# Will this change to a Trainium2 kernel pass its check?

The kernel runs 3 model parts in a row (falcon, hunyuan, whisper) on the 8 cores of one Trainium2 chip. It is written with Tile and Bass and kept as a source tree under src/, which a build step joins into one file. The check builds it, runs it in the instruction-level simulator with the race detector on, and compares the outputs with a reference. The source before the change passes.

## The change

~~~diff
--- a/src/common/layout.py
+++ b/src/common/layout.py
@@ -49,17 +49,21 @@
     mean=(3,), var=(4,), gps=(6, 7, 6), bps=(5,), xps=(6, 7),
     up=(0, 1, 2, 3, 4, 5), dn=(0, 1, 2, 3, 4, 0, 1, 2, 3, 4, 0, 1, 2, 3, 4, 0, 1, 0),
 )
-WHISPER = dict(memT=R1, w_up=R0, w_down=R2, w_coO=R0 + 22528, w_coC=R0 + 25088)
+WHISPER = dict(
+    mem0=R3 + 9856, mem1=R3 + 12416, **{f"mem{f}": R2 + 2560 * (f - 2) for f in range(2, 6)},
+    **{f"turned{f}": R2 + 10240 + 2560 * f for f in range(6)},
+    w_up=R0, w_down=R2, w_coO=R0 + 22528, w_coC=R0 + 25088,
+)
 WHISPER_EARLY = [(E1, R2), (E2, E3), (R4 + 9280, R4 + 17856)]
-WHISPER_BESIDE = [(R3, E2), (R1 + 15360, R1 + 16896), (R5, R5 + 11072), (R4 + 17856, R0), (R0 + 31744, R5),
-                  (R1 + 25344, R3), (R0 + 16896, R0 + 22528)]
+WHISPER_BESIDE = [(R3, E2), (R1, R1 + 16896), (R5, R5 + 11072), (R4 + 17856, R0), (R0 + 31744, R5), (R1 + 25344, R3),
+                  (R0 + 16896, R0 + 22528)]
 WHISPER_BEHIND = [(R1 + 16896, R1 + 25344), (R0 + 26368, R0 + 31744), (R0 + 12800, R0 + 16896), (R4, R4 + 9280),
                   (R2 + 12800, R2 + 16896), (R2 + 19712, R1)]
 WHISPER_KEPT = WHISPER_BESIDE + WHISPER_BEHIND
 WHISPER_BANKS = dict(
     lnA=(5,), hT=(7, 5), b_qkv=(2,), xres=(3,), qk=(6,), v=(7,),
     qkT=(5,), qkcT=(7,), s=(6, 5, 7), sPT=(6,), smix=(5,),
-    memT=(0, 1), kv=(2, 3, 4), kv_late=(6, 7),
+    kv=(2, 3, 4), kv_late=(6, 7),
     x=(5, 6), gram=(7,),
     cqrows=(0,), cqgb=(5,), cq=(7,), cqT=(7,), cqcT=(5,),
     cs=(0, 3), PT=(0, 3, 1, 4), norm=(0,), co=(2,), coc=(5,),
@@ -80,6 +84,9 @@
     _apart("hunyuan's first weights beside falcon's down phase", down + FALCON_KEPT + first)
     x = [(FALCON["outbuf"], FALCON["outbuf"] + 24 * KB)]
     x.append((FALCON["outbuf"] + 24 * KB, FALCON["outbuf"] + 32 * KB))
+    turned = _of(WHISPER, mem0=2560, mem1=2560, mem2=10240, turned0=15360)
+    _apart("whisper's frames beside hunyuan's self-attention", x[1:] + turned + _of(
+        HUNYUAN, zn=4096, wmod2=5632, z=4224, w_o=30976, w_cq=30976, wckv=5632, qT=24640) + EARLY + HUNYUAN_KEPT)
     norm = _of(HUNYUAN, hT=16896, zn=4096, z=4224, wmod2=5632, w_o=30976, wckv=5632, qT=8288)
     first = [span for span in first if span[1] <= R2 + 29920]
     first = [span for span in first if span[0] >= R2 + 16896 or span[1] <= R2]
@@ -88,9 +95,8 @@
               recv=33792, cAll=16896, rall=3072, x2tok=2112)
     _apart("whisper's first weights beside hunyuan's ffn", ffn + HUNYUAN_KEPT + WHISPER_EARLY)
     down = _of(HUNYUAN, part=8448, w_down=16896, hid=9216, t4=5632, o=2112, recv=33792, x2tok=2112)
-    down += _of(WHISPER, memT=15360)
     _apart("whisper's first stages beside hunyuan's down projection", down + HUNYUAN_KEPT + WHISPER_EARLY + WHISPER_BESIDE)
-    late = _of(WHISPER, memT=15360, w_up=12800, w_down=12800, w_coO=2560, w_coC=1280)
+    late = _of(WHISPER, w_up=12800, w_down=12800, w_coO=2560, w_coC=1280)
     outg = (HUNYUAN["outg"], HUNYUAN["outg"] + 2816)
     _apart("whisper's x beside its own tiles", late + WHISPER_KEPT + WHISPER_EARLY + [outg])
 
--- a/src/common/planner.py
+++ b/src/common/planner.py
@@ -115,20 +115,18 @@
     for word in words.split():
         jobs[word[0]](*map(int, word[1:]))
 class Background:
-    def __init__(self, stream, units, clash, mark):
-        self.stream, self.units, self.clash, self.mark = stream, units, clash, mark
-        self.evacuate, self.pending = None, ""
+    def __init__(self, stream, units, mark):
+        self.stream, self.units, self.mark, self.evacuate = stream, units, mark, None
         self.loads = []
     def run(self, names, load=True):
         for name in names.split():
-            assert not self.clash(self.pending, name), (self.pending, name)
             after = self.units.pop(name)()
             self.settle()
-            self.evacuate, self.pending = after, name
+            self.evacuate = after
             if self.loads and load:
                 self.stream.behind([self.loads.pop(0)], self.mark())
     def settle(self):
         if self.evacuate:
             self.evacuate()
-        self.evacuate, self.pending = None, ""
+        self.evacuate = None
 
--- a/src/hunyuan/ahead.py
+++ b/src/hunyuan/ahead.py
@@ -17,7 +17,7 @@
     k.start()
     k.m01 = k.keep("mall22", [128, 8, 22])
     return [k.m01]
-def plan_ahead(k, f, loaded):
+def plan_ahead(k, f, loaded, turned_frames):
     op, send = f.plan.op, f.plan.send
     f.plan.add_banks("tp", len(k.memory.banks["tp"]))
     alloc_stats(k)
@@ -54,9 +54,11 @@
             first = op(f"{tag}.{n}", {pe: (us, emit)}, deps, 52.5 + 0.1 * t0, opens="tp", scope="h_" + tag)
             done = op(f"{tag}.{n}.out", {engine: (us_out, out)}, [first], 4, closes=[first], scope="h_" + tag)
             turned[t0 // 2].append(done)
-    plan_qkv(k, f, op, turned, bias)
+    projected = plan_qkv(k, f, op, turned, bias)
     settled = f.settle("settle_parts", "all", f.copied[3, 3], 9.0, 8.5)
-    plan_text_kv(k, op, plan_loads(k, f, turned[NT // 2 - 1], settled), settled)
+    text, last = plan_loads(k, f, turned[NT // 2 - 1], settled)
+    plan_text_kv(k, op, text, settled)
+    turned_frames.plan(f, lambda: k.bank("tp", [128, 5, 128], BF, name="memT"), last, projected)
 def plan_text_kv(k, op, loaded, settled):
     at = lambda name, engine, us, emit, deps, prio, **kw: op(
         f"h_text.{name}", {engine: (us, emit)}, deps, prio, scope="h_text", **kw)
@@ -96,7 +98,7 @@
         ("w_cq", 4.0, w_cq, [*turned, f.down_pe[3, 0]]),
     ):
         last = ops[name] = f.load("h_" + name, size, emit, [last, *free], prio=61)
-    return ops["text"]
+    return ops["text"], ops["own_rows"]
 def plan_qkv(k, f, op, turned, bias):
     def alloc():
         alloc_norm(k)
@@ -133,4 +135,5 @@
             b = op(f"h_{tag}", {"pe": (0.27, scores)}, [out[t] for t in (i, 3)], 58, opens="tp", scope="h_" + tag)
             most = lambda u=u, i=i, s=s: max_of(k, k.units[u], i, 0, keys, s)
             op(f"h_{tag}.dve", {"dve": (0.62, most)}, [b], 6, closes=[b], scope="h_" + tag)
+    return a
 
--- a/src/hunyuan/plan.py
+++ b/src/hunyuan/plan.py
@@ -23,7 +23,7 @@
 def take_rows(k, outbuf, stored):
     k.x = [outbuf[t // 2].view(D, 4 * (t % 2), 4) for t in range(NT)]
     k.x_stored = stored
-def to_self_attention(k):
+def to_self_attention(k, frames):
     nc = k.nc
     k.Kall = k.keep("Kall", [128, 8, 2, M_TXT], BF, "early")
     k.Vall = k.keep("Vall", [128, 8, 2, 2, E + 1], BF, "early")
@@ -36,13 +36,18 @@
         mod_matvec(k, k.wm2, k.cols[0:KT], part2[:])
         k.exchange.broadcast(k.m2[:], part2[:], repeat="R p t -> S p R t")
         text_share(k)
-    self_attention(k, second, lambda: turn_vectors(k))
-def load_w_co(k, store):
+    def last():
+        turn_vectors(k)
+        frames.both(2, 0, 1)
+    self_attention(k, second, last)
+    frames.store(0, 1)
+def load_w_co(k, store, frames):
     k.stream.after_arrival("w_co", [], k.mixg[1][:])
     store()
+    frames.store(2, 3, 4, 5)
     k.wco = square(k, "w_co", rows_apart)
     k.stream.section("w_co", [k.wco.loads()])
-def to_x1(k):
+def to_x1(k, frames):
     nc = k.nc
     nc.scalar.preload_act_table_set("natural_log_exp_and_others")
     k.xpT = k.keep("xpT", [128, KT, OWN])
@@ -53,7 +58,8 @@
     mod_finish(k, k.m2[:], k.modT[:, 0:KT], k.vecT[:, 0:KT])
     residual_base(k)
     turn_mix(k, 0)
-    warm_pe(k, 3, 7)
+    for n, (f, half) in enumerate([(2, 1)] + [(f, half) for f in (3, 4, 5) for half in range(2)]):
+        frames.both(f, half, 4 + n % 2)
     turn_mix(k, 1)
     for g in range(0, KT, 4):
         o_group(k, g)
--- a/src/schedule.py
+++ b/src/schedule.py
@@ -8,18 +8,20 @@
 from src.whisper import plan as whisper
 from src.whisper.context import Whisper
 from src.whisper.loads import load_first as load_whisper
+from src.whisper.turned import Turned
 def run(program):
     f, h, w = Falcon(program), Hunyuan(program), Whisper(program)
+    frames = Turned(w)
     falcon.up_to_gelu(f)
     def ahead(*args):
         hunyuan.take_rows(h, f.outbuf, f.out)
-        return plan_ahead(h, *args)
+        plan_ahead(h, *args, frames)
     falcon.down_and_out(f, lambda: receive(h), lambda: hunyuan.plan_first(h), ahead)
-    hunyuan.to_self_attention(h)
-    hunyuan.load_w_co(h, lambda: falcon.store_last(f))
-    hunyuan.to_x1(h)
+    hunyuan.to_self_attention(h, frames)
+    hunyuan.to_x1(h, frames)
+    hunyuan.load_w_co(h, lambda: falcon.store_last(f), frames)
     hunyuan.to_x2(h)
-    hunyuan.ffn_up(h, load_next=lambda: load_whisper(w))
+    hunyuan.ffn_up(h, load_next=lambda: load_whisper(w, frames.spill))
     tiles = [*hunyuan.down_tiles(h), *whisper.receive_tiles(w)]
     program.exchange.open(Block(tiles, 13 + 20))
     whisper.take_rows(w, h.outg[0])
--- a/src/whisper/background.py
+++ b/src/whisper/background.py
@@ -1,32 +1,22 @@
 from src.common.base import ALU, BF, F32, block
 from src.common.evacuate import ACT, DVE, copy, shift
 from src.common.planner import Background
-from src.common.tensor import turn
 from src.whisper.config import HF, NF, NK
 from src.whisper.vectors import vector_units
 def background(k):
-    clash = lambda pending, name: pending[:1] == "T" and name[0] not in "TD" and pending[1] == name[1]
-    return Background(k.stream, kv_units(k), clash, lambda: k.last)
+    return Background(k.stream, kv_units(k), lambda: k.last)
 def kv_units(k):
     nc = k.nc
-    k.memT = k.at("memT", [128, NK, HF], BF)
     k.kn = k.keep("kn", [128, 2 * HF], BF)
     k.vn = k.keep("vn", [128, NF, 320], BF)
     k.b_ckf = k.keep("b_ckf", [128, 3])
     k.kv = "kv"
-    def transpose(f, half):
-        def unit():
-            pt = k.bank("memT", [128, 5, 128], BF)
-            k.last = turn(nc, [(pt[:, a, :], k.mem[f][:, 5 * half + a :: NK]) for a in range(5)], k.ident)
-            dst = k.memT[:, 5 * half : 5 * half + 5, block(f)]
-            return lambda: copy(nc, (DVE, ACT)[half], dst, pt[:])
-        return unit
     def k_heads(f, n):
         cell = {}
         dst, bias = k.kn[:, block(NF * n + f)], k.b_ckf[:, n : n + 1]
         cols = slice(192 * n, 192 * n + 128)
         def multiply(half):
-            of_mem = lambda a: k.memT[:, a, block(f)]
+            of_mem = lambda a: k.memT[f][:, a, :]
             k.last = k.w_ck.stationary(nc, cell["ps"][:], of_mem, cols, range(5 * half, 5 * half + 5))
         def first():
             cell["ps"] = k.bank(k.kv, [128, 128], F32)
@@ -45,7 +35,7 @@
             for a in range(NK):
                 for b in range(2):
                     nc.tensor.matmul(
-                        ps[64 * b : 64 * b + 64, :], lhsT=k.w_ck.row(a)[:, 128:192], rhs=k.memT[:, a, block(f + b)],
+                        ps[64 * b : 64 * b + 64, :], lhsT=k.w_ck.row(a)[:, 128:192], rhs=k.memT[f + b][:, a, :],
                         start=a == 0, stop=a == NK - 1,
                     )
             def out():
@@ -58,10 +48,10 @@
         cell = {}
         def first():
             cell["ps"] = ps = k.bank(k.kv, [128, 320], F32)
-            k.last = k.w_cv.moving(nc, ps[:], lambda a: k.memT[:, a, block(f)], ts=range(0, 5))
+            k.last = k.w_cv.moving(nc, ps[:], lambda a: k.memT[f][:, a, :], ts=range(0, 5))
         def second():
             ps = cell["ps"]
-            k.last = k.w_cv.moving(nc, ps[:], lambda a: k.memT[:, a, block(f)], ts=range(5, NK))
+            k.last = k.w_cv.moving(nc, ps[:], lambda a: k.memT[f][:, a, :], ts=range(5, NK))
             return lambda: nc.vector.tensor_tensor(out=k.vn[:, f, :], in0=ps[:], in1=k.b_cvb[:], op=ALU.add)
         return [first, second]
     k_bias, norms, own, v_bias = vector_units(k)
@@ -69,7 +59,6 @@
     for f in range(NF):
         v = v_block(f)
         for n in range(2):
-            units[f"T{f}{n}"] = transpose(f, n)
             for part, unit in zip(("a", "b", ""), k_heads(f, n)):
                 units[f"K{f}{n}{part}"] = unit
             units[f"V{f}{n}"] = v[n]
--- a/src/whisper/loads.py
+++ b/src/whisper/loads.py
@@ -5,20 +5,19 @@
 from src.whisper.config import CW, D, NF, NK, NM, UP
 def weight(k, name, cols, per=None, n=NK, **how):
     return Weight(k, name, rows_along(k.ins[name][:, :], n), n, cols, per, **how)
-def load_first(k):
+def load_first(k, spill):
     ins, early = k.ins, "early"
     k.w_qkv = [weight(k, "w_" + n, CW, frame=early) for n in "qkv"]
     k.w_ck = weight(k, "w_ck", 320, 5, frame=early)
-    k.mem = [k.ahead(f"mem{f}", [128, D], BF) for f in range(NF)]
+    k.memT = [k.ahead(f"memT{f}", [128, NK, 128], BF) for f in range(NF)]
     k.w_cv = weight(k, "w_cv", 320, 5, frame=early)
     k.w_oO = k.ahead("w_oO", [128, NC, CW], BF)
     k.w_oC = k.ahead("w_oC", [128, 2, CW], BF)
     k.w_cq = weight(k, "w_cq", CW, frame=early)
-    memr = ins["mem"][:, :].rearrange("(f p) d -> p f d", p=128)
     wo = ins["w_o"][:, :].rearrange("(i r) c -> r i c", r=320)
     mid = ins["w_o"][:, :].rearrange("(i r) c -> i r c", r=320)[:, 128:192].rearrange("i (s q) c -> i s (q c)", q=2)
     def mem(*fs):
-        return [Load(k.mem[f], [(k.mem[f][:], memr[:, f])]) for f in fs]
+        return [Load(k.memT[f], [(k.memT[f][:], spill[f])]) for f in fs]
     w_o = [Load(k.w_oO, [(k.w_oO[:, 0::2], wo[0:128]), (k.w_oO[:, 1::2], wo[192:320])])]
     w_o += [Load(k.w_oC, [(k.w_oC[:].rearrange("p q c -> p (q c)"), mid)])]
     w_qkv = [w.load(0) for w in k.w_qkv]
@@ -27,7 +26,7 @@
     k.stream.section("whisper", [vectors(k), w_qkv, mem(0) + k.w_ck.loads(), mem(1, 2)])
 def load_rest(k):
     k.stream.section("whisper_rest", k.rest)
-    k.first += [tile[:] for tile in (k.w_oO, *k.mem[1:])]
+    k.first += [tile[:] for tile in (k.w_oO, *k.memT[1:])]
 def vectors(k):
     rows = [
         ("rowsA", D, ("g_a", "b_a")), ("rowsB", D, ("g_c", "b_c", "g_m", "b_m")),
--- a/src/whisper/plan.py
+++ b/src/whisper/plan.py
@@ -72,58 +72,58 @@
     swap_c(k)
     project_qkv(k, 2)
     self_transposes(k)
-    run("T00 T01")
+    run("k_bias K00")
     self_scores(k, 0)
     self_scores(k, 1)
     evacuate_v(k)
-    run("k_bias K00a K01a D50")
+    run("K01 D50")
     self_softmax(k, 0)
     self_softmax(k, 1)
     self_mix_transpose(k, (0, 1))
     self_mix(k, (0, 1))
     gather_mixO(k)
-    run("K00b D51")
+    run("D51 K10")
     self_transposes_c(k)
-    run("T10")
+    run("D52")
     self_scores(k, 2)
-    run("T11 D52")
+    run("K11 K20")
     self_softmax(k, 2)
-    run("K01b T20")
+    run("K21")
     self_mix_transpose(k, (2,))
     self_mix(k, (2,))
     gather_mixC(k)
     row_tables(k)
     late_constants(k)
-    run("K10 K11 T21")
+    run("M0 K30")
     down.finish(3)
     down.store(1, 2, 3)
-    run("M0 own K20")
+    run("own K31")
     k.res1 = residual(k, k.xb, 4, 0, "res1")
-    o_projection(k, lambda: run("K21 T30"), lambda: run("T31"))
+    o_projection(k, lambda: run("M2"), lambda: run("K40"))
 def to_cross_mix(k, down):
     bg, run, warm = k.bg, k.bg.run, lambda n, bank: keep_warm(k, n, bank)
-    run("norms K30")
+    run("norms K41")
     down.finish(4)
-    run("T40 K31")
+    run("K50")
     fold_cq(k)
     down.finish(5)
     down.store(4, 5)
     bg.loads += late_weights(k)
-    run("T41 M2")
+    run("K51")
     spread_cq(k)
-    run("K40")
+    run("M4")
     swap_k(k, 0, 4)
     down.settle()
-    run("T50 T51 K41")
+    run("v_bias V00")
     cross_q(k)
-    run("K50 K51 M4 v_bias", load=False)
+    run("V01", load=False)
     swap_cq(k)
     cross_q_tiles(k)
     bg.settle()
     swap_k(k, 4, 6)
     k.kv = "kv_late"
     k.res2 = residual(k, k.x1f, 5, 2, "res2", more=6)
-    run("V00 V01 V10 V11")
+    run("V10 V11")
     bg.settle()
     swap_v(k, 0, 2)
     cross_scores(k, 0)
--- /dev/null
+++ b/src/whisper/turned.py
@@ -0,0 +1,39 @@
+from src.common.base import BF
+from src.common.evacuate import ACT, DVE, copy
+from src.common.planner import Later
+from src.common.stream import Load
+from src.common.tensor import turn
+from src.whisper.config import D, NF, NK
+class Turned:
+    def __init__(self, k):
+        self.k, self.mem, self.out, self.banks = k, {}, {}, {}
+        self.spill = k.nc.dram_tensor("whisper_mem_turned", [NF, 128, NK, 128], BF)
+    def load(self, *fs):
+        k, rows = self.k, self.k.ins["mem"][:, :].rearrange("(f p) d -> p f d", p=128)
+        for f in fs:
+            self.mem[f] = k.at(f"mem{f}", [128, D], BF)
+        k.stream.section(f"mem{fs[0]}", [[Load(self.mem[f], [(self.mem[f][:], rows[:, f])])] for f in fs])
+    def turn(self, f, half, bank):
+        turn(self.k.nc, [(bank[:, a, :], self.mem[f][:, 5 * half + a :: NK]) for a in range(5)], self.k.ident)
+    def copy(self, f, half, bank):
+        if half == 0:
+            self.out[f] = self.k.at(f"turned{f}", [128, NK, 128], BF)
+        copy(self.k.nc, (DVE, ACT)[half], self.out[f][:, 5 * half : 5 * half + 5, :], bank[:])
+    def both(self, f, half, at):
+        bank = self.k.bank("memT", [128, 5, 128], BF, at=at)
+        self.turn(f, half, bank)
+        self.copy(f, half, bank)
+    def store(self, *fs):
+        with self.k.nc.named_scope("store_turned"):
+            for f in fs:
+                self.k.nc.sync.dma_start(self.spill[f], self.out[f][:])
+    def plan(self, f, bank, after, free):
+        first = f.load("mem01", 0.7, lambda: self.load(0, 1), [after], prio=61)
+        f.load("mem25", 1.4, lambda: self.load(2, 3, 4, 5), [free], prio=61)
+        for t, half in ((0, 0), (0, 1), (1, 0), (1, 1)):
+            ps, name, us = Later(bank), f"memT{t}{half}", (0.5, 0.7)[half]
+            emit = lambda t=t, half=half, ps=ps: self.turn(t, half, ps.open())
+            a = f.op(name, {"pe": (0.7, emit)}, [first, free], 70, opens="tp", scope=name)
+            out = lambda t=t, half=half, ps=ps: self.copy(t, half, ps)
+            f.op(name + ".out", {(DVE, ACT)[half]: (us, out)}, [a], 7, closes=[a], scope=name)
+
~~~

## Review

The diff moves whisper's frame turning ahead into hunyuan's phases, at hand-set offsets in src/common/layout.py. This look starts from that hunk: which offsets and lengths do the regions R0 to R5, E1 to E3 and the hunyuan tiles have, and which bytes do mem0 to mem5 and turned0 to turned5 then share with other tiles?

~~~text
$ cat -n src/common/layout.py | sed -n '1,80p'
1	KB = 1024
2	END = 207 * KB + 512
3	SHARED = (209920, END)
4	FALCON = dict(
5	    w_up0=0, w_up1=16 * KB,
6	    x_late=0,
7	    h_in=16 * KB,
8	    w_o=32 * KB,
9	    mix_in=48 * KB,
10	    outbuf=32 * KB,
11	    own=76 * KB,
12	    h2=64 * KB,
13	    x2=80 * KB,
14	    mix_src=88 * KB,
15	    x=92 * KB, xn=100 * KB, h=108 * KB, w_qkv=124 * KB, v=148 * KB, ka=153 * KB, qa=161 * KB, pt=169 * KB,
16	    mix=181 * KB, junk=182 * KB,
17	    w_up2=92 * KB, w_up3=108 * KB, w_down1=124 * KB, w_down2=140 * KB, recv=156 * KB, part=168 * KB,
18	    rest=181 * KB,
19	)
20	FALCON_KEPT = [(189 * KB, SHARED[0])]
21	FALCON_BANKS = dict(acc=(0, 1), s0=(2,), s1=(3,), st=(4,), pv=(6, 7))
22	R4 = 0
23	R0 = R4 + 24640
24	R5 = R0 + 32768
25	E1 = R5 + 13824
26	R2 = E1 + 21440
27	R1 = R2 + 34144
28	R3 = R1 + 30976
29	E2 = R3 + 16896
30	E3 = E2 + 23904
31	HUNYUAN = dict(
32	    wmod01=R2, bm01r=R2 + 11264, wqkv=R2 + 16896, bqkvr=R2 + 28512, cond=R2 + 29568, hrows=R2 + 29920,
33	    bqkv=R2 - 1056, sq=R2 - 1568, ss=R2 - 1184, hT=R2, zn=R2 + 30048, wmod2=R3, z=R3 + 5632,
34	    w_o=R1, w_cq=R0, w_co=R2, qT=R4, kT=R4 + 3072, V=R4 + 6144, pt=R4 + 8288, mix=R4 + 22112,
35	    memx=R0 + 8128, wckv=R5 + 8192,
36	    wmod345=R0, p=R4, cpt=R4 + 4096, mix2=R4 + 7168, mix2T=R4 + 9984, q2=R4 + 12096, x2b=R4 + 13632, csq=R4 + 15744,
37	    qc=R5, cT=R5 + 3072, x2rows=R5 + 5184, rall=R5 + 8000, x2tok=R5 + 11072, cAll=R3,
38	    w_up=R1, part=R1 + 16896, w_down=R0, gate=R0 + 16896, hid=R0 + 22528,
39	    t4=R4, o=R4 + 5632, xb=R4 + 7168, u3=R4 + 17856, recv=R2, outg=R2 + 16896,
40	)
41	EARLY = [(E1, R2 - 1568), (E2, E3)]
42	HUNYUAN_KEPT = [(E3, SHARED[0])]
43	HUNYUAN_BANKS = dict(
44	    condT=(5,), modps=(6, 7, 3), b01ps=(5,), bqkvps=(6,), turnh=(4,), turnv=(0,),
45	    tp=(4, 5, 6, 7),
46	    se=(0, 1, 2, 0, 1, 5), s=(0, 1), st=(2, 4), row=(7,), pv=(6,),
47	    xot=(1, 2), mxt=(3,), acc=(0, 1, 2),
48	    cacc=(0, 1), cs=(3, 4, 7, 3, 0, 1, 4, 7), css=(2,), ctp=(5,), cpv=(6,), m2t=(2,), coacc=(0, 1, 7),
49	    mean=(3,), var=(4,), gps=(6, 7, 6), bps=(5,), xps=(6, 7),
50	    up=(0, 1, 2, 3, 4, 5), dn=(0, 1, 2, 3, 4, 0, 1, 2, 3, 4, 0, 1, 2, 3, 4, 0, 1, 0),
51	)
52	WHISPER = dict(memT=R1, w_up=R0, w_down=R2, w_coO=R0 + 22528, w_coC=R0 + 25088)
53	WHISPER_EARLY = [(E1, R2), (E2, E3), (R4 + 9280, R4 + 17856)]
54	WHISPER_BESIDE = [(R3, E2), (R1 + 15360, R1 + 16896), (R5, R5 + 11072), (R4 + 17856, R0), (R0 + 31744, R5),
55	                  (R1 + 25344, R3), (R0 + 16896, R0 + 22528)]
56	WHISPER_BEHIND = [(R1 + 16896, R1 + 25344), (R0 + 26368, R0 + 31744), (R0 + 12800, R0 + 16896), (R4, R4 + 9280),
57	                  (R2 + 12800, R2 + 16896), (R2 + 19712, R1)]
58	WHISPER_KEPT = WHISPER_BESIDE + WHISPER_BEHIND
59	WHISPER_BANKS = dict(
60	    lnA=(5,), hT=(7, 5), b_qkv=(2,), xres=(3,), qk=(6,), v=(7,),
61	    qkT=(5,), qkcT=(7,), s=(6, 5, 7), sPT=(6,), smix=(5,),
62	    memT=(0, 1), kv=(2, 3, 4), kv_late=(6, 7),
63	    x=(5, 6), gram=(7,),
64	    cqrows=(0,), cqgb=(5,), cq=(7,), cqT=(7,), cqcT=(5,),
65	    cs=(0, 3), PT=(0, 3, 1, 4), norm=(0,), co=(2,), coc=(5,),
66	    upgb=(4,), x2t=(7,), up=(0, 1, 2, 3, 4), dn=(7, 5, 0), ln3=(6,), red=(4,),
67	)
68	def _apart(what, spans):
69	    spans = sorted(spans)
70	    for (_, end), (start, _) in zip(spans, spans[1:]):
71	        assert end <= start, (what, end, start)
72	def _of(places, **sizes):
73	    return [(places[key], places[key] + size) for key, size in sizes.items()]
74	def check():
75	    for kept in (FALCON_KEPT, HUNYUAN_KEPT + EARLY, WHISPER_KEPT + WHISPER_EARLY):
76	        _apart("spans of a layer", kept + [SHARED])
77	    down = _of(FALCON, w_up0=32 * KB, outbuf=32 * KB, h2=12 * KB, own=3 * KB, x2=8 * KB, w_down1=32 * KB,
78	               recv=24 * KB, rest=8 * KB)
79	    first = _of(HUNYUAN, wmod01=11264, bm01r=5632, wqkv=11616, bqkvr=1056, cond=352, hrows=192, bqkv=1056, sq=384, ss=128)
80	    _apart("hunyuan's first weights beside falcon's down phase", down + FALCON_KEPT + first)
~~~

With R2 at 92672 and R1 at 126816, mem2 to turned5 fill R2 to R2+25600, overlapping hT, wqkv and later w_co; mem0 and mem1 lie behind z in R3. The diff also thins the units after bg.loads in src/whisper/plan.py, while each unit run without load=False pops one load as long as loads are left. Which units and loads follow there, and what takes the loads that are left?

~~~text
$ cat -n src/whisper/plan.py | sed -n '88,164p'
88	    self_scores(k, 2)
89	    run("T11 D52")
90	    self_softmax(k, 2)
91	    run("K01b T20")
92	    self_mix_transpose(k, (2,))
93	    self_mix(k, (2,))
94	    gather_mixC(k)
95	    row_tables(k)
96	    late_constants(k)
97	    run("K10 K11 T21")
98	    down.finish(3)
99	    down.store(1, 2, 3)
100	    run("M0 own K20")
101	    k.res1 = residual(k, k.xb, 4, 0, "res1")
102	    o_projection(k, lambda: run("K21 T30"), lambda: run("T31"))
103	def to_cross_mix(k, down):
104	    bg, run, warm = k.bg, k.bg.run, lambda n, bank: keep_warm(k, n, bank)
105	    run("norms K30")
106	    down.finish(4)
107	    run("T40 K31")
108	    fold_cq(k)
109	    down.finish(5)
110	    down.store(4, 5)
111	    bg.loads += late_weights(k)
112	    run("T41 M2")
113	    spread_cq(k)
114	    run("K40")
115	    swap_k(k, 0, 4)
116	    down.settle()
117	    run("T50 T51 K41")
118	    cross_q(k)
119	    run("K50 K51 M4 v_bias", load=False)
120	    swap_cq(k)
121	    cross_q_tiles(k)
122	    bg.settle()
123	    swap_k(k, 4, 6)
124	    k.kv = "kv_late"
125	    k.res2 = residual(k, k.x1f, 5, 2, "res2", more=6)
126	    run("V00 V01 V10 V11")
127	    bg.settle()
128	    swap_v(k, 0, 2)
129	    cross_scores(k, 0)
130	    cross_qc_tile(k)
131	    cross_softmax(k, 0)
132	    def value(f, load=True):
133	        run("V%d0 V%d1" % (f, f), load=load)
134	        bg.settle()
135	        swap_v(k, f, f + 1)
136	    value(2)
137	    cross_scores(k, 1)
138	    cross_softmax(k, 1)
139	    k.nc.scalar.preload_act_table_set("gelu_apprx_tanh_and_others")
140	    value(3)
141	    value(4, load=False)
142	    cross_norm(k, 0)
143	    value(5, load=False)
144	    cross_transpose(k, 0, 0)
145	    cross_transpose(k, 1, 0)
146	    cross_transpose(k, 0, 1)
147	    cross_transpose(k, 1, 1)
148	    warm(1, 6)
149	    cross_mix(k, [(g, f) for g in range(2) for f in range(4)] + [(0, 4), (1, 4)])
150	    cross_norm(k, 1)
151	    cross_spread(k)
152	    warm(1, 6)
153	    cross_mix(k, [(0, 5), (1, 5)], last=True)
154	    cross_out(k)
155	    gather_cmix(k)
156	def to_output(k):
157	    keep_warm(k, 6, 6)
158	    fold_up(k, (0, 1, 2))
159	    co_projection(k, lambda: keep_warm(k, 2, 3))
160	    fold_up(k, (3, 4))
161	    k.stream.behind(k.bg.loads, k.mark["x2s"])
162	    final_residual(k)
163	    keep_warm(k, 4, 6)
164	    mlp(k)
~~~

The offsets in src/common/layout.py give shared bytes but no order, so the next look goes to the plan in src/hunyuan/ahead.py. The diff there passes last and projected into turned_frames.plan. Which operation does projected name, and which readers of hT, of wqkv and of falcon's receive tile does it stand behind?

~~~text
$ cat -n src/hunyuan/ahead.py | sed -n '18,97p'
18	    k.m01 = k.keep("mall22", [128, 8, 22])
19	    return [k.m01]
20	def plan_ahead(k, f, loaded):
21	    op, send = f.plan.op, f.plan.send
22	    f.plan.add_banks("tp", len(k.memory.banks["tp"]))
23	    alloc_stats(k)
24	    def run(name, steps, deps, prio):
25	        for n, (engine, us, emit) in enumerate(steps):
26	            deps = [op(f"{name}.{n}", {engine: (us, emit)}, deps, prio, scope="h_" + name)]
27	        return deps[0]
28	    def at_once(name, steps, deps, prio):
29	        emit = lambda: [emit() for _, _, emit in steps]
30	        first = op(name, {steps[0][0]: (steps[0][1], emit)}, deps, prio, scope="h_" + name)
31	        return op(name + ".rest", {name: (sum(us + SEM_US for _, us, _ in steps[1:]), lambda: None)}, [first])
32	    part01, k.mod01 = k.keep("part01", [128, 22]), k.keep("mod01", [128, 22])
33	    silu = at_once("silu", silu_steps(k), [loaded], 50.3)
34	    matvec = matvec_steps(k, k.wm01, [slice(t, D, KT) for t in range(KT)], part01[:])
35	    share = at_once("matvec", matvec, [silu], 50.3)
36	    gather = lambda: k.exchange.broadcast(k.m01[:], part01[:], "all", repeat="R p t -> S p R t")
37	    sent = send("send_mod", gather, [share], 6, 5.0)
38	    vectors = at_once("vectors", early_vector_steps(k), [share], 50.4)
39	    heads = at_once("heads", head_vector_steps(k), [vectors], 50.4)
40	    bias = at_once("bias", bias_steps(k), [heads], 50.4)
41	    finish = lambda: mod_finish(k, k.m01[:], k.mod01[:], k.b01[:])
42	    mod = run("mod", [("dve", 0.7, finish)], [sent, vectors], 50.5)
43	    applied = []
44	    for tt in range(NT):
45	        stats = run(f"stats{tt}", stats_steps(k, tt), [f.here[tt // 2]], 51.0 + tt // 2)
46	        apply = lambda tt=tt: ln_apply(k, tt)
47	        applied.append(run(f"apply{tt}", [("dve", 0.6, apply)], [stats, *f.stored[tt // 2]], 51.1 + tt // 2))
48	    turned = {}
49	    for t0 in range(0, NT, 2):
50	        steps, deps, tag = turn_steps(k, t0, t0 + 1), [mod, *applied[t0:t0 + 2]], f"turn{t0}"
51	        turned[t0 // 2] = []
52	        for n in range(0, len(steps), 2):
53	            (pe, us, emit), (engine, us_out, out) = steps[n:n + 2]
54	            first = op(f"{tag}.{n}", {pe: (us, emit)}, deps, 52.5 + 0.1 * t0, opens="tp", scope="h_" + tag)
55	            done = op(f"{tag}.{n}.out", {engine: (us_out, out)}, [first], 4, closes=[first], scope="h_" + tag)
56	            turned[t0 // 2].append(done)
57	    plan_qkv(k, f, op, turned, bias)
58	    settled = f.settle("settle_parts", "all", f.copied[3, 3], 9.0, 8.5)
59	    plan_text_kv(k, op, plan_loads(k, f, turned[NT // 2 - 1], settled), settled)
60	def plan_text_kv(k, op, loaded, settled):
61	    at = lambda name, engine, us, emit, deps, prio, **kw: op(
62	        f"h_text.{name}", {engine: (us, emit)}, deps, prio, scope="h_text", **kw)
63	    memory = at("alloc", "dve", 0.1, lambda: alloc_text(k), [settled], 4)
64	    turned, normed = [], []
65	    for g in range(2):
66	        tp = Later(lambda: k.bank("tp", [128, 4, 256], BF, name="ttp"))
67	        a = at(f"turn{g}", "pe", 0.55, lambda g=g, tp=tp: text_turn(k, g, tp.open()), [loaded, memory], 59, opens="tp")
68	        turned.append(at(f"turned{g}", "dve", 0.65, lambda g=g, tp=tp: text_turned(k, g, tp), [a], 5, closes=[a]))
69	    for i in range(2):
70	        kv, cell = Later(lambda: k.bank("tp", [128, 2, SL], F32, name="kv")), {}
71	        def scale(i=i, cell=cell):
72	            cell["ss"] = rms_scale(k, k.kz[i][:])
73	        a = at(f"kv{i}", "pe", 1.45, lambda i=i, kv=kv: text_kv(k, i, kv.open()), turned, 59, opens="tp")
74	        b = at(f"bias{i}", "dve", 0.6, lambda i=i, kv=kv: text_bias(k, i, kv), [a], 5, closes=[a])
75	        c = at(f"rms{i}", "act", 0.9, scale, [b], 5)
76	        normed.append(at(f"norm{i}", "dve", 0.3, lambda i=i, cell=cell: rms_apply(k, k.kz[i][:], cell["ss"], k.kn[i][:]), [c], 5))
77	    tq = Later(lambda: k.bank("tp", [128, 2, 2, 128], BF, name="tkn"))
78	    a = at("gain", "pe", 0.3, lambda: text_gain(k, tq.open()), normed, 59, opens="tp")
79	    at("gained", "act", 0.75, lambda: text_gained(k, tq), [a], 5, closes=[a])
80	def plan_loads(k, f, turned, settled):
81	    def w_o():
82	        k.wo = square(k, "w_o", lambda src: rows_along(src, KT))
83	        k.stream.section("w_o", [k.wo.loads()])
84	    def w_cq():
85	        k.wcq = square(k, "w_cq", rows_apart)
86	        k.stream.section("w_cq", [k.wcq.loads()])
87	    def small():
88	        k.wm2, plan_m2 = plan_wmod(k, "wmod2", 22 * 128, 11 * 128)
89	        k.stream.section("first", [plan_m2, plan_late_vectors(k)])
90	    def text():
91	        k.stream.section("text", [plan_text(k)])
92	    last, ops = f.stored[2][1], {}
93	    for name, size, emit, free in (
94	        ("small", 0.6, small, [f.down_pe[3, 2]]), ("text", 2.6, text, []), ("w_o", 4.0, w_o, []),
95	        ("own_rows", 0.3, lambda: load_own_rows(k, k.nc.sync), [settled]),
96	        ("w_cq", 4.0, w_cq, [*turned, f.down_pe[3, 0]]),
97	    ):
~~~

The listing of src/hunyuan/ahead.py did not reach the end of plan_qkv, whose result the diff names projected. The listing of src/whisper/plan.py shows load-taking units through value(3), with load=False on line 119, and line 161 handing what is left to stream.behind after fold_up at lines 158 and 160. The diff keeps fewer load-taking units. How many loads does late_weights return, and in which order do w_up, w_down, w_coO and w_coC stand?

~~~text
$ cat -n src/whisper/loads.py | sed -n '1,62p'
1	from src.common.base import BF, NC
2	from src.common.stream import Load
3	from src.common.vectors import rows_load, side_by_side
4	from src.common.weights import Weight, rows_along
5	from src.whisper.config import CW, D, NF, NK, NM, UP
6	def weight(k, name, cols, per=None, n=NK, **how):
7	    return Weight(k, name, rows_along(k.ins[name][:, :], n), n, cols, per, **how)
8	def load_first(k):
9	    ins, early = k.ins, "early"
10	    k.w_qkv = [weight(k, "w_" + n, CW, frame=early) for n in "qkv"]
11	    k.w_ck = weight(k, "w_ck", 320, 5, frame=early)
12	    k.mem = [k.ahead(f"mem{f}", [128, D], BF) for f in range(NF)]
13	    k.w_cv = weight(k, "w_cv", 320, 5, frame=early)
14	    k.w_oO = k.ahead("w_oO", [128, NC, CW], BF)
15	    k.w_oC = k.ahead("w_oC", [128, 2, CW], BF)
16	    k.w_cq = weight(k, "w_cq", CW, frame=early)
17	    memr = ins["mem"][:, :].rearrange("(f p) d -> p f d", p=128)
18	    wo = ins["w_o"][:, :].rearrange("(i r) c -> r i c", r=320)
19	    mid = ins["w_o"][:, :].rearrange("(i r) c -> i r c", r=320)[:, 128:192].rearrange("i (s q) c -> i s (q c)", q=2)
20	    def mem(*fs):
21	        return [Load(k.mem[f], [(k.mem[f][:], memr[:, f])]) for f in fs]
22	    w_o = [Load(k.w_oO, [(k.w_oO[:, 0::2], wo[0:128]), (k.w_oO[:, 1::2], wo[192:320])])]
23	    w_o += [Load(k.w_oC, [(k.w_oC[:].rearrange("p q c -> p (q c)"), mid)])]
24	    w_qkv = [w.load(0) for w in k.w_qkv]
25	    k.rest = [mem(3, 4), w_o + mem(5), k.w_cq.loads() + k.w_cv.loads()]
26	    k.first += [load.tile[:] for load in [*w_qkv, *k.w_ck.loads(), *k.w_cq.loads(), *k.w_cv.loads()]]
27	    k.stream.section("whisper", [vectors(k), w_qkv, mem(0) + k.w_ck.loads(), mem(1, 2)])
28	def load_rest(k):
29	    k.stream.section("whisper_rest", k.rest)
30	    k.first += [tile[:] for tile in (k.w_oO, *k.mem[1:])]
31	def vectors(k):
32	    rows = [
33	        ("rowsA", D, ("g_a", "b_a")), ("rowsB", D, ("g_c", "b_c", "g_m", "b_m")),
34	        ("rowsO", CW, ("b_o", "b_co", "b_down")), ("b_ck", 320, ("b_ck",)), ("b_cv", 320, ("b_cv",)),
35	        ("b_cq", CW, ("b_cq",)), ("b_up", UP, ("b_up",)),
36	    ]
37	    loads = []
38	    for name, width, inputs in rows:
39	        tile = k.ahead(name, [len(inputs), width], BF)
40	        setattr(k, name, tile)
41	        loads.append(rows_load(k, tile, inputs))
42	    k.b_qkv = k.ahead("b_qkv", [1, 3 * CW], BF)
43	    return loads + [side_by_side(k, k.b_qkv, ("b_q", "b_k", "b_v"), CW)]
44	def late_weights(k):
45	    k.w_coO = k.at("w_coO", [128, NC, CW], BF)
46	    k.w_coC = k.at("w_coC", [64, 4, CW], BF)
47	    wco = k.ins["w_co"][:, :].rearrange("(i r) c -> r i c", r=320)
48	    k.w_up = weight(k, "w_up", UP, 1, whole=True)
49	    k.w_down = weight(k, "w_down", D, 1, NM, whole=True)
50	    co = [Load(k.w_coO, [(k.w_coO[:, 0::2], wco[0:128])]), Load(k.w_coO, [(k.w_coO[:, 1::2], wco[192:320])])]
51	    co += [Load(k.w_coC, [(k.w_coC[:], wco[128:192])])]
52	    return co + k.w_up.loads() + k.w_down.loads(split=2)
~~~

The earlier lines of src/hunyuan/ahead.py showed plan_loads and plan_text_kv but stopped before the end of plan_qkv, whose return is projected in the diff. To close the overlap of mem2 to turned5 with hT and wqkv: which operation is a, which of q, k, v projections precede it, and on which engine?

~~~text
$ cat -n src/hunyuan/ahead.py | sed -n '97,140p'
97	    ):
98	        last = ops[name] = f.load("h_" + name, size, emit, [last, *free], prio=61)
99	    return ops["text"]
100	def plan_qkv(k, f, op, turned, bias):
101	    def alloc():
102	        alloc_norm(k)
103	        alloc_heads(k)
104	        alloc_attention(k)
105	    ready = op("alloc", {"dve": (1.4, alloc)}, [f.down_pe[3, 3]], 4, scope="h_alloc")
106	    out = {}
107	    for tt in range(NT):
108	        tag, where = f"qkv{tt}", ("s0", "s1")[tt % 2]
109	        at = lambda what, engine, us, emit, deps, prio, tag=tag, **kw: op(
110	            f"h_{tag}.{what}", {engine: (us, emit)}, deps, prio, scope="h_" + tag, **kw)
111	        qk, vv = Later(lambda: f.acc("acc", (128, 2, SL), name="qk")), Later(lambda w=where: f.acc(w, (128, SL), name="vv"))
112	        tq, cell = Later(lambda: k.bank("tp", [128, 4, 128], BF, name="tq")), {}
113	        def matmul(tt=tt, qk=qk, vv=vv):
114	            qkv_matmul(k, tt, qk.open(), vv.open())
115	        def bias_out(tt=tt, qk=qk, vv=vv, cell=cell):
116	            cell["z"] = k.z.next()
117	            qkv_bias(k, tt, qk.tile, vv.tile, cell["z"])
118	        def scale(cell=cell):
119	            cell["ss"] = rms_scale(k, cell["z"][:])
120	        def apply(cell=cell):
121	            cell["zn"] = k.zn.next()
122	            rms_apply(k, cell["z"][:], cell["ss"], cell["zn"][:, :, 0:E])
123	        a = at("mm", "pe", 2.95, matmul, [*turned[tt // 2], ready], 60 + tt, opens=("acc", where))
124	        b = at("bias", "dve", 0.85, bias_out, [a, bias], 4, closes=[(a, "acc"), (a, where)])
125	        c = at("rms", "act", 1.65, scale, [b], 4)
126	        d = at("norm", "dve", 0.5, apply, [c], 3)
127	        e = at("turn", "pe", 0.3, lambda tq=tq, cell=cell: qk_turn(k, cell["zn"], tq.open()), [d], 52, opens="tp")
128	        out[tt] = at("out", "act", 0.8, lambda tt=tt, tq=tq: qk_out(k, tt, tq), [e], 3, closes=[e])
129	    for n in range(2):
130	        for i in range(3):
131	            u, s, tag, keys = n, Later(lambda: k.bank("tp", [128, 512], F32, name="se")), f"max{n}{i}", range(0, 512)
132	            scores = lambda u=u, i=i, s=s: scores_of(k, k.units[u], i, keys, s.open())
133	            b = op(f"h_{tag}", {"pe": (0.27, scores)}, [out[t] for t in (i, 3)], 58, opens="tp", scope="h_" + tag)
134	            most = lambda u=u, i=i, s=s: max_of(k, k.units[u], i, 0, keys, s)
135	            op(f"h_{tag}.dve", {"dve": (0.62, most)}, [b], 6, closes=[b], scope="h_" + tag)
~~~

late_weights lists three w_co loads, then w_up, then w_down. After that list is added, load-taking units were 2+1+3+4+2+2 = 14 before, and are 1+1+2+2+2+2 = 10 now. The name a stays with the last qkv matmul, closing the name question. How does fold_up read w_up, and where else in src is bg.loads popped or Weight.loads defined?

~~~text
$ grep -rnE 'def fold_up|def loads|bg\.loads|\.loads\.pop|def behind|NK,|NK =|NM =|UP =|def after_arrival|def load\(|def rest|def section|def whole|whole=|def at\(|def ahead|def store_last|\.w_up|\.wco\b' src
src/hunyuan/cross.py:131:                w, opens = k.wco.row(kt)[:, block(g + mm)], mm == 0 and kt == 0
src/hunyuan/plan.py:43:    k.wco = square(k, "w_co", rows_apart)
src/hunyuan/plan.py:44:    k.stream.section("w_co", [k.wco.loads()])
src/whisper/config.py:4:NK = 10
src/whisper/config.py:8:UP = 640
src/whisper/config.py:9:NM = 5
src/whisper/mlp.py:6:from src.whisper.config import CW, EPS, NK, NM, T
src/whisper/mlp.py:8:def fold_up(k, ms):
src/whisper/mlp.py:13:        k.w_up.stationary(nc, k.upgb_ps[:, m, :], lambda a: k.lnB[:, a, 2:4], slice(m, None, NM), last=False)
src/whisper/mlp.py:46:        k.w_up.stationary(nc, ups[m][:], lambda a: k.X2[:, a, :], slice(m, None, NM))
src/whisper/mlp.py:83:    k.y3 = k.keep("y3", [128, NK, T], BF)
src/whisper/plan.py:4:from src.whisper.config import CW, D, HF, NF, NK, T, TC
src/whisper/plan.py:25:    k.X1 = k.keep("X1", [128, NK, T], BF)
src/whisper/plan.py:33:    k.X2 = k.keep("X2", [128, NK, T], BF)
src/whisper/plan.py:111:    bg.loads += late_weights(k)
src/whisper/plan.py:161:    k.stream.behind(k.bg.loads, k.mark["x2s"])
src/whisper/vectors.py:6:from src.whisper.config import CW, EPS, NA, NB, NK, T, TC
src/whisper/vectors.py:63:    ps = k.bank(key, [128, NK, n], F32)
src/whisper/vectors.py:66:    cols = k.keep(name, [128, NK, n], dtype)
src/whisper/self_attn.py:7:from src.whisper.config import CW, D, NK, SCALE, T
src/whisper/self_attn.py:19:    k.hT = k.keep("hT", [128, NK, T], BF)
src/whisper/loads.py:5:from src.whisper.config import CW, D, NF, NK, NM, UP
src/whisper/loads.py:6:def weight(k, name, cols, per=None, n=NK, **how):
src/whisper/loads.py:48:    k.w_up = weight(k, "w_up", UP, 1, whole=True)
src/whisper/loads.py:49:    k.w_down = weight(k, "w_down", D, 1, NM, whole=True)
src/whisper/loads.py:52:    return co + k.w_up.loads() + k.w_down.loads(split=2)
src/whisper/background.py:12:    k.memT = k.at("memT", [128, NK, HF], BF)
src/whisper/background.py:38:        def whole():
src/whisper/context.py:13:    def ahead(self, name, shape, dtype):
src/schedule.py:14:    def ahead(*args):
src/common/arena.py:3:BANK = 2048
src/common/arena.py:50:    def at(self, key, shape, dtype, name=None, plus=0):
src/common/stream.py:18:    def section(self, name, plan):
src/common/stream.py:34:    def after_arrival(self, name, loads, ap):
src/common/stream.py:38:    def behind(self, loads, inst):
src/common/vectors.py:15:    def load(self):
src/common/weights.py:9:    def __init__(self, k, key, src, n, cols, per=None, whole=False, plus=0, name=None, frame=None):
src/common/weights.py:24:    def load(self, i, queue=None, cols=None):
src/common/weights.py:29:    def loads(self, split=1):
src/common/planner.py:49:    def load(self, name, mbytes, emit, deps=(), prio=0, pace=None):
(50 lines in all)
~~~

The grep pointed to src/common/weights.py line 29 for loads, src/whisper/mlp.py line 8 for fold_up, and to w_up read at mlp.py line 13; it was cut at 40 of 50 lines, so it is not complete. With per=1 and n=NK=10, does loads give one load per row tile, so that 10 pops after the 3 w_co loads leave w_up rows unloaded?

~~~text
$ cat -n src/common/weights.py | sed -n '1,70p'
1	from src.common.base import BF, P
2	from src.common.stream import Load
3	from src.common.tensor import chain
4	def rows_apart(src):
5	    return src.rearrange("(t p) c -> p t c", p=P)
6	def rows_along(src, n):
7	    return src.rearrange("(p t) c -> p t c", t=n)
8	class Weight:
9	    def __init__(self, k, key, src, n, cols, per=None, whole=False, plus=0, name=None, frame=None):
10	        self.n, self.cols, self.per = n, cols, per or n
11	        self.src = src if callable(src) else lambda t0, m: src[:, t0 : t0 + m, :]
12	        def place(t0, m):
13	            if key in k.memory.places:
14	                return k.at(key, [P, m, cols], BF, name, plus + 2 * cols * t0)
15	            return k.keep(name or key, [P, m, cols], BF, frame)
16	        one, self.chunks = place(0, n) if whole else None, []
17	        for t0 in range(0, n, self.per):
18	            m = min(self.per, n - t0)
19	            tile = one if whole else place(t0, m)
20	            self.chunks.append((tile, tile[:, t0 : t0 + m, :] if whole else tile[:], t0, m))
21	    def row(self, t):
22	        _, part, t0, _ = self.chunks[t // self.per]
23	        return part[:, t - t0, :]
24	    def load(self, i, queue=None, cols=None):
25	        tile, part, t0, m = self.chunks[i]
26	        if cols is None:
27	            return Load(tile, [(part, self.src(t0, m))], queue)
28	        return Load(tile, [(part[:, :, cols], self.src(t0, m)[:, :, cols])], queue)
29	    def loads(self, split=1):
30	        if split == 1:
31	            return [self.load(i) for i in range(len(self.chunks))]
32	        width = self.cols // split
33	        ranges = [slice(lo, lo + width) for lo in range(0, self.cols, width)]
34	        return [self.load(i, cols=cols) for i in range(len(self.chunks)) for cols in ranges]
35	    def _ends(self, ts, last):
36	        return dict(first=ts[0] == 0, last=ts[-1] == self.n - 1 if last is None else last)
37	    def stationary(self, nc, out, act, cols=slice(None), ts=None, last=None):
38	        ts = ts or range(self.n)
39	        return chain(nc, out, [(self.row(t)[:, cols], act(t)) for t in ts], **self._ends(ts, last))
40	    def moving(self, nc, out, act, cols=slice(None), ts=None, last=None):
41	        ts = ts or range(self.n)
42	        return chain(nc, out, [(act(t), self.row(t)[:, cols]) for t in ts], **self._ends(ts, last))
~~~

The same grep names section, after_arrival and behind in src/common/stream.py at lines 18, 34 and 38; the diff moves load_w_co, which calls after_arrival and the stores, behind to_x1, and it opens two sections in the plan. On which queue do these loads go, and does issuing a load late in emission order leave its tile unwritten for an earlier reader?

~~~text
$ cat -n src/common/stream.py | sed -n '1,70p'
1	from typing import NamedTuple
2	from src.common.ordering import hold, wait_for
3	RING = 24
4	class Load(NamedTuple):
5	    tile: object
6	    parts: list
7	    queue: object = None
8	def rows_of(ap):
9	    return ap.rearrange("(o n) -> o n", o=1)
10	class Stream:
11	    def __init__(self, tc):
12	        self.tc, self.nc = tc, tc.nc
13	        self.ring = [tc.alloc_semaphore(f"stream{i}") for i in range(RING)]
14	        self.turn = 0
15	    def _sem(self):
16	        self.turn += 1
17	        return self.ring[(self.turn - 1) % RING]
18	    def section(self, name, plan):
19	        nc, sems = self.nc, [self._sem() for _ in plan]
20	        total = [16 * sum(len(load.parts) for load in group) for group in plan]
21	        done = {(sem, n): [load.tile for load in group] for sem, n, group in zip(sems, total, plan)}
22	        assert len({sem.num for sem, _ in done}) == len(done), "a section takes more semaphores than the ring has"
23	        with nc.named_scope("load_" + name), self.tc.tile_critical(name="load_" + name, done=done):
24	            for sem, group in zip(sems, plan):
25	                for load in group:
26	                    for out, src in load.parts:
27	                        (load.queue or nc.sync).dma_start(out=out, in_=src).then_inc(sem, 16)
28	    def plain(self, *loads, queue=None):
29	        last = None
30	        for load in loads:
31	            for out, src in load.parts:
32	                last = (load.queue or queue or self.nc.sync).dma_start(out=out, in_=src)
33	        return last
34	    def after_arrival(self, name, loads, ap):
35	        with self.nc.named_scope("load_" + name):
36	            hold(self.nc.sync, ap)
37	            self.plain(*loads)
38	    def behind(self, loads, inst):
39	        for n, load in enumerate(loads):
40	            first = self.plain(load)
41	            if n == 0:
42	                wait_for(self.tc, first, inst, "keep bulk loads out of the exchange's way")
~~~

The grep put fold_up at src/whisper/mlp.py line 8 and its w_up read at line 13, with lnB[:, a, 2:4] for each row a and the w_up columns slice(m, None, NM). The plan lines call fold_up at lines 158 and 160, before the remaining loads are emitted at line 161. Which rows of w_up does the first fold_up read, and do any lines there load w_up first?

~~~text
$ cat -n src/whisper/mlp.py | sed -n '1,60p'
1	from src.common.base import ALU, BF, F32
2	from src.common.evacuate import ACT, DVE, copy, gelu, scale
3	from src.common.norms import rsqrt_pool
4	from src.common.ordering import hold, no_order
5	from src.common.tensor import accumulate, chain, turn
6	from src.whisper.config import CW, EPS, NK, NM, T
7	from src.whisper.project import token_sums, token_variance
8	def fold_up(k, ms):
9	    nc = k.nc
10	    if ms[0] == 0:
11	        k.upgb_ps = k.bank("upgb", [128, NM, 2], F32)
12	    for m in ms:
13	        k.w_up.stationary(nc, k.upgb_ps[:, m, :], lambda a: k.lnB[:, a, 2:4], slice(m, None, NM), last=False)
14	        nc.tensor.matmul(k.upgb_ps[:, m, :], lhsT=k.b_up[:, m::NM], rhs=k.second[:], start=False, stop=True)
15	    if ms[-1] == NM - 1:
16	        k.upGB = k.keep("upGB", [128, NM, 2])
17	        copy(nc, ACT, k.upGB[:], k.upgb_ps[:])
18	def final_residual(k):
19	    nc = k.nc
20	    pt = k.bank("x2t", [T, 2, 80], F32)
21	    turn(nc, [(pt[:, m, :], k.x2f[:, m, :]) for m in range(2)], k.identf)
22	    k.res3 = k.keep("res3", [T, CW])
23	    copy(nc, DVE, k.res3[:].rearrange("t (q m) -> t m q", m=2), pt[:])
24	def mlp(k):
25	    nc = k.nc
26	    ups = [k.bank("up", [128, T], F32) for m in range(NM)]
27	    dn = [k.bank("dn", [128, n, T], F32) for n in (5, 3, 2)]
28	    bc = k.keep("ln3_bc", [128, 2, T])
29	    dg = k.keep("ln3_dg", [T, 2, 2, T], BF)
30	    k.hid = k.keep("hid", [128, NM, T], BF)
31	    pre = k.keep("pre", [128, NM, T])
32	    bc_ps = []
33	    def diagonal_hi(c, col, act=False):
34	        dst, src = dg[:, c, 0, :], k.ident[:T, :T]
35	        scale(nc, ACT if act else DVE, dst, src, col)
36	    def diagonal_lo(c, col):
37	        nc.vector.scalar_tensor_tensor(
38	            out=dg[:, c, 1, :], in0=k.ident[:T, :T], scalar=col, in1=dg[:, c, 0, :], op0=ALU.mult, op1=ALU.subtract
39	        )
40	    def spread_matmul(c):
41	        bc_ps.append(k.bank("ln3", [128, T], F32))
42	        chain(nc, bc_ps[c][:], [(k.ones[:T, 0:128], dg[:, c, n, :]) for n in range(2)])
43	    def spread_copy(c):
44	        copy(nc, ACT, bc[:, c, :], bc_ps[c][:])
45	    def up(m):
46	        k.w_up.stationary(nc, ups[m][:], lambda a: k.X2[:, a, :], slice(m, None, NM))
47	    def center(m):
48	        nc.vector.scalar_tensor_tensor(
49	            out=pre[:, m, :], in0=bc[:, 0, :], scalar=k.upGB[:, m, 0:1], in1=ups[m][:], op0=ALU.mult,
50	            op1=ALU.add,
51	        )
52	    def activate(m):
53	        eng = nc.gpsimd if m % 2 else nc.vector
54	        eng.tensor_tensor(out=pre[:, m, :], in0=pre[:, m, :], in1=bc[:, 1, :], op=ALU.mult)
55	        gelu(nc, k.hid[:, m, :], pre[:, m, :], k.upGB[:, m, 1:2])
56	    up(0)
57	    up(1)
58	    tot, nmean = token_sums(k, k.ST2, "ln3")
59	    diagonal_hi(0, nmean, act=True)
60	    var = token_variance(k, tot, EPS)
~~~

Weight.loads gives one load per chunk where split is 1, as for w_up, so 3 plus 10 loads precede w_down, and fold_up reads all 10 rows at mlp.py line 13. Ten pops reach row 6; rows 7 to 9 are emitted at line 161. stream.py showed sync as the default queue. Is there another user of bg or of its loads in src, and which code handles DRAM tensors like the spill?

~~~text
$ grep -rnE '\bbg\b|Background|\.loads\.pop|dram_tensor|late_weights' src
src/whisper/plan.py:10:from src.whisper.loads import late_weights, load_rest
src/whisper/plan.py:48:    k.bg = background(k)
src/whisper/plan.py:49:    k.bg.units.update(down.units)
src/whisper/plan.py:50:    run, warm = k.bg.run, lambda n, bank=4: keep_warm(k, n, bank)
src/whisper/plan.py:104:    bg, run, warm = k.bg, k.bg.run, lambda n, bank: keep_warm(k, n, bank)
src/whisper/plan.py:111:    bg.loads += late_weights(k)
src/whisper/plan.py:122:    bg.settle()
src/whisper/plan.py:127:    bg.settle()
src/whisper/plan.py:134:        bg.settle()
src/whisper/plan.py:161:    k.stream.behind(k.bg.loads, k.mark["x2s"])
src/whisper/loads.py:44:def late_weights(k):
src/whisper/background.py:3:from src.common.planner import Background
src/whisper/background.py:9:    return Background(k.stream, kv_units(k), clash, lambda: k.last)
src/common/planner.py:117:class Background:
src/common/planner.py:129:                self.stream.behind([self.loads.pop(0)], self.mark())
~~~

In src/common/stream.py, section issues its DMAs inside tile_critical with semaphores of the stream's ring, and plain issues its DMAs without a semaphore of its own. The spill in the diff is written by a plain sync DMA and read back through section, so the order of that DRAM pair is open, as is the treatment of unwritten tile parts. Does lib track DRAM tensors and refuse reads of unwritten parts?

~~~text
$ grep -rnE '(dram|DRAM|uninit|unwritten|never written|before.*writ)' lib/concourse/tile.py
(library or docs, not printed)
~~~

The src grep listed planner.py line 129 as the pop and no other use of bg.loads but plan.py lines 111 and 161, so the count of 10 stands. The lib grep pointed to lib/concourse/tile.py lines 666, 1815, 2555 and 2652. Around line 2555, does Tile track an ordinary DRAM tensor such as the spill, or leave its store and loads unordered?

~~~text
$ cat -n lib/concourse/tile.py | sed -n '2530,2606p'
(library or docs, not printed)
~~~

Lines 2554 to 2557 of lib/concourse/tile.py concern the address space of shared HBM only and did not show whether the spill is ordered, so that stays open. The decisive lines are plan.py 111 to 161, loads.py 44 to 52, weights.py 29 to 31 and mlp.py 8 to 14. Does the check find the w_up rows that fold_up reads too early?

## Verdict

1. The change turns whisper's frames during falcon and hunyuan, spills them to DRAM, reads them back turned, and drops the T units from whisper's background work.
2. Background.run hands out one late load per unit run without load=False, as long as loads are left. late_weights (loads.py 50-52, weights.py 29-31) orders 3 w_co loads, 10 w_up rows, then w_down.
3. Before, the load-taking units after plan.py line 111 were 2+1+3+4+2+2 = 14, with load=False on line 119 and on value(4) and value(5). 14 covers the 3+10 = 13 loads up to the last w_up row.
4. Now they are K51, M4, v_bias and V00, V10 and V11, value(2), value(3): 1+1+2+2+2+2 = 10. That ends at w_up row 6.
5. fold_up at lines 158 and 160 reads all ten rows (mlp.py 13). Rows 7, 8 and 9 are emitted only by stream.behind at line 161. The grep over src shows no other pop. This weighs most: a bad read.
6. Open: the DRAM order of spill store and load; the reuse of hT and wqkv by mem2 to turned5, where projected is the last qkv matmul; mem0 and mem1 over falcon's receive tile; the moved load_w_co. Offsets beside z and wmod2 are apart. These weigh less.

Forecast: bad read.

## The check

~~~text
tile_stack_falcon_hunyuan_whisper.py: 52 modules, 3566 lines
E   concourse.bass_interp.WorkerFailure: Worker process crashed during simulation: 1 (exit code 1), 2 (exit code 1), 4 (exit code 1), 7 (exit code 1), 8 (exit code 1)
E   Worker 1 raised RuntimeError: Attempt to read data for sbuf tensor w_up_863_17247 (id: 504) accessed memory that's potentially conflicting with
E     - w_down_654_12976 (debug: Some(OpDebugInfo(OpDebugInfoData { op_name: None, tensorizer_id: None, filename: Some("tile_stack_falcon_hunyuan_whisper.py"), lineno: Some(138), bass_funcname: Some("common_arena__Arena.tile"), kernel_name: Some("test_tile_stack_falcon_hunyuan_whisper:timed_kernel"), 
E    [len(self.mem_ids) = 540]
E   caused by RuntimeError: in instruction I-25960: OpDebugInfo(OpDebugInfoData { op_name: None, tensorizer_id: None, filename: Some("tile_stack_falcon_hunyuan_whisper.py"), lineno: Some(510), bass_funcname: Some("common_tensor__chain"), kernel_name: Some("test_tile_stack_falcon_hunyuan_whisper:timed_kernel"), 
E   (The other workers' errors are in this exception's `raised`, and on stderr.)
1 failed
~~~

## Finding the cause

The check confirmed a bad read: a read of w_up met bytes last written by w_down, hunyuan's earlier tenant of R0, in an instruction built by common_tensor__chain. Rows 7 to 9 are the ones suspected from the count. Which address range or caller lines does check.log give for this read, and do they name fold_up in src/whisper/mlp.py?

~~~text
$ grep -rnE 'Attempt to read|fold_up|conflicting|instruction I-25960|Race|uninitialized' check.log
23:RuntimeError: in instruction I-25960: OpDebugInfo(OpDebugInfoData { op_name: None, tensorizer_id: None, filename: Some("tile_stack_falcon_hunyuan_whisper.py"), lineno: Some(510), bass_funcname: Some("common_tensor__chain"), kernel_name: Some("test_tile_stack_falcon_hunyuan_whisper:
39:RuntimeError: Attempt to read data for sbuf tensor w_up_863_17247 (id: 504) accessed memory that's potentially conflicting with
43:RuntimeError: in instruction I-25960: OpDebugInfo(OpDebugInfoData { op_name: None, tensorizer_id: None, filename: Some("tile_stack_falcon_hunyuan_whisper.py"), lineno: Some(510), bass_funcname: Some("common_tensor__chain"), kernel_name: Some("test_tile_stack_falcon_hunyuan_whisper:
59:RuntimeError: Attempt to read data for sbuf tensor w_up_863_17247 (id: 504) accessed memory that's potentially conflicting with
63:RuntimeError: in instruction I-25960: OpDebugInfo(OpDebugInfoData { op_name: None, tensorizer_id: None, filename: Some("tile_stack_falcon_hunyuan_whisper.py"), lineno: Some(510), bass_funcname: Some("common_tensor__chain"), kernel_name: Some("test_tile_stack_falcon_hunyuan_whisper:
79:RuntimeError: Attempt to read data for sbuf tensor w_up_863_17247 (id: 504) accessed memory that's potentially conflicting with
83:RuntimeError: in instruction I-25960: OpDebugInfo(OpDebugInfoData { op_name: None, tensorizer_id: None, filename: Some("tile_stack_falcon_hunyuan_whisper.py"), lineno: Some(510), bass_funcname: Some("common_tensor__chain"), kernel_name: Some("test_tile_stack_falcon_hunyuan_whisper:
99:RuntimeError: Attempt to read data for sbuf tensor w_up_863_17247 (id: 504) accessed memory that's potentially conflicting with
103:RuntimeError: in instruction I-25960: OpDebugInfo(OpDebugInfoData { op_name: None, tensorizer_id: None, filename: Some("tile_stack_falcon_hunyuan_whisper.py"), lineno: Some(510), bass_funcname: Some("common_tensor__chain"), kernel_name: Some("test_tile_stack_falcon_hunyuan_whisper
119:RuntimeError: Attempt to read data for sbuf tensor w_up_863_17247 (id: 504) accessed memory that's potentially conflicting with
136:E   Worker 1 raised RuntimeError: Attempt to read data for sbuf tensor w_up_863_17247 (id: 504) accessed memory that's potentially conflicting with
139:E   caused by RuntimeError: in instruction I-25960: OpDebugInfo(OpDebugInfoData { op_name: None, tensorizer_id: None, filename: Some("tile_stack_falcon_hunyuan_whisper.py"), lineno: Some(510), bass_funcname: Some("common_tensor__chain"), kernel_name: Some("test_tile_stack_falcon_h
~~~

check.log prints one message for each raising worker, instruction I-25960 from common_tensor__chain reading w_up; the printed lines, which are cut off, show neither a row nor fold_up. The link to fold_up rests on the source lines, which put rows 7 to 9 behind that read. The patch restores four pops before fold_up. Does the check then pass, or show something beyond this read?

The message names a read of w_up in common_tensor__chain whose bytes were last written through hunyuan's w_down; both lie at R0 in src/common/layout.py. Background.run in src/common/planner.py emits one late load per unit run without load=False, and late_weights in src/whisper/loads.py lists 3 w_co loads and then 10 w_up rows, 13 in all. After line 111 of the old src/whisper/plan.py the units popped 2+1+3+4+2+2 = 14. With the diff the units there pop 1+1+2+2+2+2 = 10: three T units left those lines, V01 came under load=False, and value(4), value(5) kept load=False. Rows 7, 8 and 9 are then emitted by stream.behind only after fold_up, which reads all ten rows through Weight.stationary in src/whisper/mlp.py line 13, so those reads likely meet w_down's bytes.

~~~diff
--- a/src/whisper/plan.py
+++ b/src/whisper/plan.py
@@ -138,9 +138,9 @@
     cross_softmax(k, 1)
     k.nc.scalar.preload_act_table_set("gelu_apprx_tanh_and_others")
     value(3)
-    value(4, load=False)
+    value(4)
     cross_norm(k, 0)
-    value(5, load=False)
+    value(5)
     cross_transpose(k, 0, 0)
     cross_transpose(k, 1, 0)
     cross_transpose(k, 0, 1)
~~~

The four units of value(4) and value(5) take four more loads, 10+4 = 14, so the 3 w_co loads, all 10 w_up rows and one part of w_down are emitted before fold_up. The check likely passes.

~~~text
tile_stack_falcon_hunyuan_whisper.py: 52 modules, 3566 lines
Relative error of output 0 in the simulator: 4.741e-03
Relative error of output 1 in the simulator: 5.486e-03
Relative error of output 2 in the simulator: 7.072e-03
1 passed
~~~

The fix was run again with one part left out at a time (lines of the changed kernel):
- src/whisper/plan.py:141: needed; without it: E   concourse.bass_interp.WorkerFailure: Worker process crashed during simulation: 3 (exit code 1), 4 (exit code 1), 5 (exit code 1), 6 (exit code 1), 7 (exit code 1), 8 (exit code 1)
- src/whisper/plan.py:143: needed; without it: E   concourse.bass_interp.WorkerFailure: Worker process crashed during simulation: 3 (exit code 1), 4 (exit code 1), 5 (exit code 1), 6 (exit code 1)

## Why

Background.run in src/common/planner.py emits one late load for each unit run with loading on while loads are left, and late_weights lists three w_co loads, ten w_up rows, then w_down. After late_weights in src/whisper/plan.py, the old source took 14 loads before fold_up; the change took 10, so w_up rows 7, 8 and 9 were emitted after fold_up, which reads all ten rows. The failing run's printed lines name a read of w_up that met w_down's bytes, but show neither row nor fold_up. With load=False removed from value(4) and value(5), 14 loads, the check passed; with either removal left out, 12 loads, the run crashed, though its printed line gives no cause.

The old and the fixed source emitted all thirteen w_co and w_up loads before fold_up and passed; the changed one emitted ten and failed.

Read before the verdict: src/common/layout.py:1-80, src/whisper/plan.py:88-164, src/hunyuan/ahead.py:18-97, src/whisper/loads.py:1-62, src/hunyuan/ahead.py:97-140, src/common/weights.py:1-70, src/common/stream.py:1-70, src/whisper/mlp.py:1-60, lib/concourse/tile.py:2530-2606.
